# Will this change to a Trainium2 kernel pass its check?

The kernel runs 3 model parts in a row (ast, sdxl, stablelm) on the 8 cores of one Trainium2 chip. It is written with Tile and Bass and kept as a source tree under src/, which a build step joins into one file. The check builds it, runs it in the instruction-level simulator with the race detector on, and compares the outputs with a reference. The source before the change passes.

## The change

~~~diff
--- a/src/ast/attention.py
+++ b/src/ast/attention.py
@@ -1,8 +1,7 @@
-from src.ast.config import CHUNKS, EPS, HEADS, NORM_BANKS, PIECES, WIDTH
-from src.common.dims import ALU
+from src.ast.config import CHUNKS, EPS, HEADS, NORM_BANKS, PIECES
 from src.common.mlp import Norm, share
 from src.common.qkv import GROUPS, Split, kqv
-from src.common.residual import project
+from src.common.residual import project, seed
 def qkv(k, p, i, x, filler, after_own=lambda: None):
     cols = p.cols
     g, b = (lambda c, key=key: p.early.get((key, i), c) for key in ("g_a", "b_a"))
@@ -11,13 +10,15 @@
     kqv(k, p, Split(f"ast{i}", HEADS, CHUNKS, bias=lambda b: cols.by_layer("b_kq", i, b), warm=2), after_own)
 def out(k, p, i):
     nc = k.nc
-    k.dve.wait(nc.vector, p.x_mark)
     k.loaded(f"b_o{i}", nc.vector)
-    m = k.dve.tick(nc.vector.tensor_tensor(p.xb[:, :WIDTH], p.x[:, :WIDTH], p.wide_of("b_o", i), op=ALU.add))
+    tally, mark = p.x_mark
+    tally.wait(nc.vector, mark)
+    bias, banks = p.wide_of("b_o", i), k.arena.banks[4:6]
+    seeds = [seed(k, bank, n, (0, p.x[:, at : at + n], bias[:, at : at + n])) for (_, _, at, n), bank in zip(PIECES, banks)]
     k.stream.window(10, p.got["mix_last"])
-    k.warm(8, k.arena.banks[5])
+    k.warm(7, k.arena.banks[3])
     for name in ("mix", "mix_last"):
         tally, mark = p.got[name]
         tally.wait(nc.tensor, mark)
-    project(k, p, f"ast{i}_o", p.mix_in, CHUNKS, PIECES, k.arena.banks[0:2], m)
+    project(k, p, f"ast{i}_o", p.mix_in, CHUNKS, PIECES, banks, seeds)
 
--- a/src/ast/layer.py
+++ b/src/ast/layer.py
@@ -17,7 +17,7 @@
     def first_steps():
         p.cols.turn(k.arena.banks[6])
         ones_row(k, p.K, slice(0, HEADS.units))
-        p.x_mark = k.dve.tick(nc.vector.tensor_copy(p.x[:, :WIDTH], p.x_in[:]))
+        p.x_mark = k.dve, k.dve.tick(nc.vector.tensor_copy(p.x[:, :WIDTH], p.x_in[:]))
     def clear_rest():
         rest = slice(HEADS.units, 5)
         clear_qk(k, p.Q, p.K, p.V, rest)
@@ -40,7 +40,8 @@
             between = {3 * (n + 1): stage for n, stage in enumerate(stages)}
             mlp(k, p, i, True, lambda: memory.keys_values(k, sdxl), lambda: memory.send(k, sdxl), between)
 def gather(k, p, y0_all):
-    k.dve.wait(k.nc.gpsimd, p.x_mark)
+    tally, mark = p.x_mark
+    tally.wait(k.nc.gpsimd, mark)
     k.exchange.send("y0", lambda me, to: [(p.y0[:, :], y0_all[me * OWN : (me + 1) * OWN, :])] if to == 0 else [])
     k.exchange.got("y0")
 
--- a/src/ast/mlp.py
+++ b/src/ast/mlp.py
@@ -1,7 +1,7 @@
 from src.ast.config import CHUNKS, EPS, NORM_BANKS, OWN_BLOCKS, PIECES
 from src.common.dims import OWN
-from src.common.mlp import Mlp, Norm, biased, hid_ready, hidden, share
-from src.common.residual import add
+from src.common.mlp import Mlp, Norm, hid_ready, hidden, seeds, share
+from src.common.residual import accumulate, settle
 SDXL_WRAP = 512
 GROUPS = (((0,), None), ((1,), "pair"), ((2, 3), "die"))
 def mlp(k, p, i, last, filler, after_share=None, between={}):
@@ -21,18 +21,19 @@
     share(k, p, norm, p.x, filler)
     if after_share:
         after_share()
-    xb_mark = biased(k, p, c)
     hidden(k, p, c, between)
-    others(k, p, i)
-    own(k, p, i, xb_mark, p.y0 if last else p.x, cuts=(SDXL_WRAP,) if last else ())
-def product(k, p, i, slot, bank, at, cols, stop):
+    marks = others(k, p, i, lambda: seeds(k, p, c, PIECES, k.arena.banks[4:6]))
+    own(k, p, i, marks, p.y0 if last else p.x, cuts=(SDXL_WRAP,) if last else ())
+def terms(k, p, i, slot, at, cols):
     w = k.stream.use(f"ast{i}_down")
     for m in range(OWN_BLOCKS):
         hid_ready(k, p, m)
-        lhsT = p.hid[:, m, slot * OWN : (slot + 1) * OWN]
-        ins = k.nc.tensor.matmul(bank.ap[:OWN, :cols], lhsT=lhsT, rhs=w[:, m, at : at + cols], start=m == 0, stop=stop and m == OWN_BLOCKS - 1)
+        yield p.hid[:, m, slot * OWN : (slot + 1) * OWN], w[:, m, at : at + cols]
+def product(k, p, i, slot, bank, at, cols):
+    for m, (lhsT, rhs) in enumerate(terms(k, p, i, slot, at, cols)):
+        ins = k.nc.tensor.matmul(bank.ap[:OWN, :cols], lhsT=lhsT, rhs=rhs, start=m == 0, stop=m == OWN_BLOCKS - 1)
     return ins
-def others(k, p, i):
+def others(k, p, i, seeds):
     nc, ex = k.nc, k.exchange
     engines = ((nc.vector, k.dve), (nc.scalar, k.act))
     for n, slot in enumerate((3, 2, 1)):
@@ -42,7 +43,7 @@
             if n == 0:
                 sent.wait(eng, sent.at)
             bank.claim(nc.tensor)
-            k.pe.wait(eng, k.pe.tick(product(k, p, i, slot, bank, at, cols, True)))
+            k.pe.wait(eng, k.pe.tick(product(k, p, i, slot, bank, at, cols)))
             dst, src = p.part[:, slot - 1, at : at + cols], bank.ap[:OWN, :cols]
             tally.tick(nc.vector.tensor_copy(dst, src) if j == 0 else nc.scalar.copy(dst, src))
             bank.give(tally)
@@ -50,21 +51,23 @@
             tally.wait(nc.gpsimd, tally.at)
         move = [(p.part[:, slot - 1, :], p.sums_in[:, slot - 1, :])]
         ex.send("sum", lambda me, to: move, distances=(slot,), ends=lambda d: f"sum{d}")
-def own(k, p, i, xb_mark, x, cuts):
+        if n == 0:
+            marks = seeds()
+    return marks
+def own(k, p, i, seeds, x, cuts):
     nc, banks = k.nc, k.arena.banks[4:6]
     got = {slot: k.exchange.got(f"sum{slot}") for slot in (3, 2, 1)}
-    for (_, _, at, cols), bank in zip(PIECES, banks):
-        bank.claim(nc.tensor)
-        ins = product(k, p, i, 0, bank, at, cols, False)
+    for (_, _, at, cols), bank, mark in zip(PIECES, banks, seeds):
+        k.dve.wait(nc.tensor, mark)
+        ins = accumulate(k, bank, cols, terms(k, p, i, 0, at, cols))
     k.stream.release(f"ast{i}_down", k.pe.tick(ins))
     k.stream.window((0, 8)[i], *got.values())
     for slot in (3, 2, 1):
         tally, mark = got[slot]
         tally.wait(nc.tensor, mark)
         for (_, _, at, cols), bank in zip(PIECES, banks):
-            rhs = p.sums_in[:, slot - 1, at : at + cols]
-            ins = nc.tensor.matmul(bank.ap[:OWN, :cols], lhsT=k.ident[:OWN, :OWN], rhs=rhs, start=False, stop=slot == 1)
+            ins = accumulate(k, bank, cols, [(k.ident[:OWN, :OWN], p.sums_in[:, slot - 1, at : at + cols])])
             if slot == 1:
-                k.pe.wait(nc.vector, k.pe.tick(ins))
-                p.x_mark = add(k, x, p.xb, bank, at, cols, xb_mark, cuts)
+                k.pe.tick(ins)
+                settle(k, p, x, bank, at, cols, cuts)
 
--- a/src/ast/plan.py
+++ b/src/ast/plan.py
@@ -30,7 +30,6 @@
         a = k.arena
         self.x_in = a.put("x_in", [OWN, WIDTH], BF16, SHARED + SHARED_PLAN["PT1"][0])
         self.x = a.kept("x", [OWN, WIDTH], F32, tag="ast_x")
-        self.xb = a.kept("xb", [OWN, WIDTH], F32, tag="ast_xb")
         self.y0 = a.put("ast_y0", [OWN, WIDTH], BF16, KEPT + KEPT_PLAN["x"][0] + 3072)
         self.wide = a.kept("wide", [OWN, 2 * len(WIDE_KEYS), WIDTH], BF16, tag="ast_wide")
         self.hTq = self.hT_all = a.shared("ast_hT", [P, DIE, CHUNKS, OWN], BF16)
--- a/src/common/arena.py
+++ b/src/common/arena.py
@@ -7,7 +7,7 @@
     cols=(256, 1024),
     wide=(1280, 9216),
     x=(10496, 5120),
-    xb=(15616, 5120),
+    b_down=(15616, 2560),
     xn=(20736, 2560),
     hT=(23296, 1920),
     mix_in=(25216, 1920),
--- a/src/common/mlp.py
+++ b/src/common/mlp.py
@@ -1,5 +1,6 @@
 from src.common.dims import ACTF, ALU, OWN, P
 from src.common.norm import layer_norm
+from src.common.residual import seed
 class Norm:
     def __init__(self, eps, gain, shift, banks, groups, lands_on=(), **layer_norm):
         self.eps, self.gain, self.shift, self.banks = eps, gain, shift, banks
@@ -30,9 +31,11 @@
         ex.send(names[distances[-1]], to_slot, distances=distances, ends=lambda d: names[d])
     for _, name in c.groups[1:]:
         p.got[name] = ex.got(name)
-def biased(k, p, c):
+def seeds(k, p, c, pieces, banks):
     k.loaded(c.wide[0], k.nc.vector)
-    return k.dve.tick(k.nc.vector.tensor_tensor(p.xb[:, : c.width], p.x[:, : c.width], c.wide[1], op=ALU.add))
+    tally, mark = p.x_mark
+    tally.wait(k.nc.vector, mark)
+    return [seed(k, bank, n, (0, p.x[:, at : at + n], c.wide[1][:, at : at + n])) for (_, _, at, n), bank in zip(pieces, banks)]
 def hidden(k, p, c, between={}):
     nc, banks = k.nc, k.arena.banks
     unit, p.hid_marks = 0, {}
--- a/src/common/norm.py
+++ b/src/common/norm.py
@@ -9,6 +9,7 @@
         self.xn_free = []
         self.hT_free = []
         self.measured = 0
+        self.placed = []
     def start(self, k):
         k.pool.tick(k.nc.gpsimd.memset(self.small[:, 7:8], -0.5))
 def measure(k, src, tally, mark):
@@ -43,7 +44,11 @@
     marks = []
     for a, z in ((0, half), (half, blocks)):
         part = slice(a * P, z * P)
+        for at, tally, mark in b.placed:
+            if at < z * P:
+                tally.wait(nc.vector, mark)
         marks.append(k.dve.tick(nc.vector.tensor_scalar(b.xn[:, part], x[:, part], mean, rs, ALU.subtract, ALU.mult)))
+    b.placed = []
     if filler:
         filler()
     turned = []
--- a/src/common/proj.py
+++ /dev/null
@@ -1,6 +0,0 @@
-def tokens_major(k, out, lhs, w, order, col, cols, start=True, stop=True):
-    for n, c in enumerate(order):
-        last = n == len(order) - 1
-        ins = k.nc.tensor.matmul(out, lhsT=lhs[:, c, :], rhs=w[:, c, col : col + cols], start=start and n == 0, stop=stop and last)
-    return ins
-
--- a/src/common/residual.py
+++ b/src/common/residual.py
@@ -1,36 +1,52 @@
-from src.common.dims import ALU, OWN
+from src.common.dims import ALU, F32, OWN, P
 from src.common.norm import measure
-from src.common.proj import tokens_major
-def project(k, p, layer, lhs, chunks, pieces, banks, xb_mark, late=()):
+def seed(k, bank, cols, *sources):
+    nc = k.nc
+    k.dve.wait(nc.tensor, k.idle_mark)
+    bank.claim(nc.tensor)
+    m = k.pe.tick(nc.tensor.matmul(bank.ap[:, :cols], lhsT=k.idle[:, :P], rhs=k.idle[:, :cols], start=True, stop=True))
+    k.pe.wait(nc.vector, m)
+    for at, x, bias in sources:
+        k.dve.tick(nc.vector.tensor_tensor(bank.ap[:OWN, at : at + x.shape[-1]], x, bias, op=ALU.add))
+    return k.dve.at
+def accumulate(k, bank, cols, terms):
+    for lhsT, rhs in terms:
+        ins = k.nc.tensor.matmul(bank.ap[:OWN, :cols], lhsT=lhsT, rhs=rhs, start=False, stop=True, skip_group_check=True)
+    return ins
+def project(k, p, layer, lhs, chunks, pieces, banks, seeds, late=()):
     nc = k.nc
     order = [c for c in range(chunks) if c not in late] + list(late)
     early = len(order) - len(late)
-    def part(piece, bank, numbers):
+    def part(piece, bank, these):
         entry, col, _, cols = piece
         w = k.stream.use(f"{layer}{entry}")
-        if 0 in numbers:
-            bank.claim(nc.tensor)
-        out, these = bank.ap[:OWN, :cols], [order[n] for n in numbers]
-        return tokens_major(k, out, lhs, w, these, col, cols, start=0 in numbers, stop=chunks - 1 in numbers)
+        return accumulate(k, bank, cols, [(lhs[:, c, :], w[:, c, col : col + cols]) for c in these])
     if late:
-        for piece, bank in zip(pieces, banks):
-            part(piece, bank, range(early))
+        for piece, bank, mark in zip(pieces, banks, seeds):
+            k.dve.wait(nc.tensor, mark)
+            part(piece, bank, order[:early])
         tally, mark = p.got["mix_last"]
         tally.wait(nc.tensor, mark)
-    for n, (piece, bank) in enumerate(zip(pieces, banks)):
+    for n, (piece, bank, mark) in enumerate(zip(pieces, banks, seeds)):
         entry, _, at, cols = piece
-        m = k.pe.tick(part(piece, bank, range(early if late else 0, chunks)))
+        k.dve.wait(nc.tensor, mark)
+        m = k.pe.tick(part(piece, bank, order[early if late else 0 :]))
         if n + 1 == len(pieces) or pieces[n + 1][0] != entry:
             k.stream.release(f"{layer}{entry}", m)
-        k.pe.wait(nc.vector, m)
-        p.x_mark = add(k, p.x, p.xb, bank, at, cols, xb_mark)
-def add(k, x, xb, bank, at, cols, xb_mark, cuts=()):
-    k.dve.wait(k.nc.vector, xb_mark)
-    part = slice(at, at + cols)
-    m = k.dve.tick(k.nc.vector.tensor_tensor(x[:, part], bank.ap[:OWN, :cols], xb[:, part], op=ALU.add))
-    bank.give(k.dve)
+        settle(k, p, p.x, bank, at, cols)
+def settle(k, p, x, bank, at, cols, cuts=()):
+    nc, m = k.nc, k.pe.at
     edges = [at] + [c for c in cuts if at < c < at + cols] + [at + cols]
-    for a, z in zip(edges, edges[1:]):
-        measure(k, x[:, a:z], k.dve, m)
-    return m
+    rounded = x.dtype != F32
+    if not rounded:
+        for a, z in zip(edges, edges[1:]):
+            measure(k, bank.ap[:OWN, a - at : z - at], k.pe, m)
+        k.dve.wait(nc.scalar, k.dve.at)
+    k.pe.wait(nc.scalar, m)
+    p.x_mark = k.act, k.act.tick(nc.scalar.copy(x[:, at : at + cols], bank.ap[:OWN, :cols]))
+    bank.give(k.act)
+    k.norm.placed.append((at, *p.x_mark))
+    if rounded:
+        for a, z in zip(edges, edges[1:]):
+            measure(k, x[:, a:z], *p.x_mark)
 
--- a/src/sdxl/cross_attention.py
+++ b/src/sdxl/cross_attention.py
@@ -1,6 +1,6 @@
 from src.common.dims import ACTF, ALU, AXIS, BF16, HEAD, OWN, P, SCALE
 from src.common.norm import layer_norm
-from src.common.residual import project
+from src.common.residual import project, seed
 from src.sdxl.config import CHUNKS, EPS, MEM, NORM_BANKS, PIECES
 GROUPS = ((0, 4), (4, 4), (8, 2))
 V_COLS = HEAD + 1
@@ -8,8 +8,6 @@
     nc, cols = k.nc, p.cols
     g, b = (lambda c: cols.get("g_c", c)), (lambda c: cols.get("b_c", c))
     ready = layer_norm(k, p.x, EPS, NORM_BANKS, g, b, filler=lambda: k.warm(10, k.arena.banks[5]))
-    k.loaded("sdxl_b_co", nc.vector)
-    xb_mark = k.dve.tick(nc.vector.tensor_tensor(p.xb[:], p.x[:], p.wide_of("b_co"), op=ALU.add))
     k.warm(1, k.arena.banks[5])
     for half, bank in enumerate(k.arena.banks[0:2]):
         w = k.stream.use(f"sdxl_cq{half}")
@@ -31,7 +29,6 @@
             p.q2_marks[half, side] = tally, tally.tick(nc.scalar.copy(dst, src[rows]) if side else nc.vector.tensor_copy(dst, src[rows]))
             bank.give(tally)
     k.norm.hT_free = [(k.pe, k.pe.at)]
-    return xb_mark
 def scores(k, p, n):
     nc = k.nc
     bank = k.arena.banks[(0, 6)[n % 2]]
@@ -117,7 +114,7 @@
     p.q2_marks, marks, rows, done = {}, [], [], []
     for name in ("mix", "mix_last"):
         k.exchange.sent(name).wait(nc.vector, k.exchange.sent(name).at)
-    xb_mark = queries(k, p, lambda: marks.extend([scores(k, p, 0), scores(k, p, 1)]))
+    queries(k, p, lambda: marks.extend([scores(k, p, 0), scores(k, p, 1)]))
     k.stream.window(52)
     k.pe.wait(nc.scalar, k.pe.at)
     warm = lambda n: k.warm(n, k.arena.banks[1])
@@ -136,11 +133,15 @@
     divided.append(values(k, p, 1, done[1]))
     turn(k, p, 0, divided[0])
     divided.append(values(k, p, 2, done[2]))
-    warm(1)
+    k.loaded("sdxl_b_co", nc.vector)
+    bias, banks = p.wide_of("b_co"), k.arena.banks[0:4]
+    start = lambda n: seed(k, banks[n], PIECES[n][3], (0, *(t[:, PIECES[n][2] : PIECES[n][2] + PIECES[n][3]] for t in (p.x, bias))))
+    seeds = [start(0)]
     turn(k, p, 1, divided[1])
-    warm(1)
+    seeds += [start(1), start(2)]
     turn(k, p, 2, divided[2])
+    seeds.append(start(3))
     nc.scalar.preload_act_table(ACTF.Gelu_apprx_tanh)
     k.act.wait(nc.tensor, k.act.at)
-    project(k, p, "sdxl_co", p.mix_in, CHUNKS, PIECES, k.arena.banks[0:4], xb_mark)
+    project(k, p, "sdxl_co", p.mix_in, CHUNKS, PIECES, banks, seeds)
 
--- a/src/sdxl/layer.py
+++ b/src/sdxl/layer.py
@@ -19,7 +19,8 @@
     cross(k, p)
     mlp(k, p, after_share, steps)
 def gather(k, p, y1_all):
-    k.dve.wait(k.nc.gpsimd, p.x_mark)
+    tally, mark = p.x_mark
+    tally.wait(k.nc.gpsimd, mark)
     k.exchange.send("y1", lambda me, to: [(p.y1[:, :], y1_all[me * OWN : (me + 1) * OWN, :])] if to == 0 else [])
     k.exchange.got("y1")
 
--- a/src/sdxl/mlp.py
+++ b/src/sdxl/mlp.py
@@ -1,9 +1,10 @@
 from src.common.dims import OWN, P
 from src.common.heads import token_runs
-from src.common.mlp import Mlp, Norm, biased, hid_ready, hidden, share
-from src.common.residual import add
+from src.common.mlp import Mlp, Norm, hid_ready, hidden, seeds, share
+from src.common.residual import accumulate, settle
 from src.sdxl.config import CHUNKS, EPS, NORM_BANKS, OWN_BLOCKS, PIECES
 ORDER = (2, 1, 0)
+SEEDS = {10: (0, 1), 11: (2,), 12: (3,)}
 def mlp(k, p, after_share, steps):
     cols = p.cols
     norm = Norm(
@@ -30,15 +31,14 @@
     k.stream.ahead = 4
     share(k, p, norm, p.x, lambda: k.warm(10, k.arena.banks[5]))
     after_share()
-    xb_mark = biased(k, p, c)
     hidden(k, p, c)
     k.stream.ahead = 5
     k.stream.window(17, (k.pe, k.pe.at))
-    partial(k, p, list(steps))
-    collect(k, p, xb_mark)
-def partial(k, p, steps):
+    marks = partial(k, p, list(steps), lambda n: seeds(k, p, c, PIECES[n : n + 1], k.arena.banks[n : n + 1]))
+    collect(k, p, marks)
+def partial(k, p, steps, seeds):
     nc, banks = k.nc, k.arena.banks
-    n = 0
+    n, marks = 0, []
     for tb in ORDER:
         for _, _, at, cols in PIECES:
             bank = banks[n % 6]
@@ -54,6 +54,8 @@
             tally.tick(nc.vector.tensor_copy(dst, src) if tally is k.dve else nc.scalar.copy(dst, src))
             bank.give(tally)
             n += 1
+            for piece in SEEDS.get(n, ()):
+                marks += seeds(piece)
             count = -(-len(steps) // (12 - n + 1))
             for step in steps[:count]:
                 step()
@@ -65,11 +67,12 @@
                 send_slot(k, p, slot)
     for i in range(2):
         k.stream.release(f"sdxl_down{i}")
+    return marks
 def send_slot(k, p, slot):
     runs = token_runs(0, at=OWN * slot)
     moves = [(p.part[q : q + n, chunk, :], p.sums_in[row : row + n, slot, :]) for row, n, chunk, q in runs]
     k.exchange.send("sums", lambda me, to: moves, distances=(slot,), ends=lambda d: f"sums{d}")
-def collect(k, p, xb_mark):
+def collect(k, p, seeds):
     nc, ex = k.nc, k.exchange
     got = {slot: ex.got(f"sums{slot}") for slot in (3, 2, 1)}
     for tally in (k.dve, k.act):
@@ -79,13 +82,11 @@
         if slot:
             tally, mark = got[slot]
             tally.wait(nc.tensor, mark)
-        for (_, _, at, cols), bank in zip(PIECES, banks):
+        for (_, _, at, cols), bank, mark in zip(PIECES, banks, seeds):
             part = slice(at, at + cols)
-            if slot == 0:
-                bank.claim(nc.tensor)
-            rhs = p.sums_in[:, slot, part] if slot else p.part[:OWN, 0, part]
-            ins = nc.tensor.matmul(bank.ap[:OWN, :cols], lhsT=k.ident[:OWN, :OWN], rhs=rhs, start=slot == 0, stop=slot == 1)
+            k.dve.wait(nc.tensor, mark)
+            ins = accumulate(k, bank, cols, [(k.ident[:OWN, :OWN], p.sums_in[:, slot, part] if slot else p.part[:OWN, 0, part])])
             if slot == 1:
-                k.pe.wait(nc.vector, k.pe.tick(ins))
-                p.x_mark = add(k, p.y1, p.xb, bank, at, cols, xb_mark, cuts=(768,))
+                k.pe.tick(ins)
+                settle(k, p, p.y1, bank, at, cols, cuts=(768,))
 
--- a/src/sdxl/plan.py
+++ b/src/sdxl/plan.py
@@ -27,9 +27,9 @@
         self.got = ast.got
         self.cols = self.columns(k)
         self.x = a.kept("x", [OWN, WIDTH], F32, tag="sdxl_x")
-        self.xb = a.kept("xb", [OWN, WIDTH], F32, tag="sdxl_xb")
         self.y1 = a.kept("x", [OWN, WIDTH], BF16, tag="sdxl_y1")
-        self.wide = a.kept("wide", [OWN, len(WIDE_KEYS), WIDTH], BF16, tag="sdxl_wide")
+        self.wide = a.kept("wide", [OWN, len(WIDE_KEYS) - 1, WIDTH], BF16, tag="sdxl_wide")
+        self.b_down = a.kept("b_down", [OWN, WIDTH], BF16)
         self.hTq, self.h_pair_read = a.shared("sdxl_hTq", [P, DIE, CHUNKS, OWN], BF16), None
         self.Q, self.K, self.V, self.PT, self.mixn, self.mix_in = ast.Q, ast.K, ast.V, ast.PT, ast.mixn, ast.mix_in
         self.maxima = ast.maxima
@@ -54,7 +54,7 @@
         self.part = a.shared("sdxl_part", [P, 3, WIDTH], BF16)
         self.sums_in = a.shared("sums_in", [OWN, 4, WIDTH], BF16)
     def wide_of(self, key):
-        return self.wide[:, WIDE_KEYS.index(key), :]
+        return self.b_down[:] if key == "b_down" else self.wide[:, WIDE_KEYS.index(key), :]
     def columns(self, k):
         parts = [(key, k.ins[f"sdxl_{key}"][:]) for key in COLUMN_KEYS]
         return Columns(k, "sdxl", KEPT + KEPT_PLAN["cols"][0] + 480, parts, SHARED + SHARED_PLAN["scratch"][0] + 512)
--- a/src/sdxl/self_attention.py
+++ b/src/sdxl/self_attention.py
@@ -1,8 +1,7 @@
-from src.common.dims import ALU
 from src.common.mlp import Norm, share
 from src.common.qkv import GROUPS, Split, kqv
-from src.common.residual import project
-from src.sdxl.config import CHUNKS, EPS, HEADS, PIECES, WIDTH, Y0_BANKS
+from src.common.residual import project, seed
+from src.sdxl.config import CHUNKS, EPS, HEADS, PIECES, Y0_BANKS
 WRAP = 768
 def qkv(k, p, y0):
     cols = p.cols
@@ -21,16 +20,19 @@
     kqv(k, p, Split("sdxl", HEADS, CHUNKS))
 def out(k, p, y0):
     nc, ex = k.nc, k.exchange
-    bias = p.wide_of("b_o")
+    bias, banks = p.wide_of("b_o"), k.arena.banks[0:4]
     k.loaded("sdxl_b_o", nc.vector)
-    k.dve.wait(nc.vector, p.x_mark)
-    k.dve.tick(nc.vector.tensor_tensor(p.xb[:, :WRAP], y0[:, :], bias[:, :WRAP], op=ALU.add))
-    m = k.dve.tick(nc.vector.tensor_tensor(p.xb[:, WRAP:], y0[:, : WIDTH - WRAP], bias[:, WRAP:], op=ALU.add))
+    tally, mark = p.x_mark
+    tally.wait(nc.vector, mark)
+    def sources(at, cols):
+        for a, z in ((at, min(at + cols, WRAP)), (max(at, WRAP), at + cols)):
+            if a < z:
+                yield a - at, y0[:, a % WRAP : a % WRAP + z - a], bias[:, a:z]
+    seeds = [seed(k, bank, cols, *sources(at, cols)) for (_, _, at, cols), bank in zip(PIECES, banks)]
     k.stream.ahead = 5
     k.stream.window(52, p.got["mix_last"])
-    k.warm(2, k.arena.banks[5])
     tally, mark = p.got["mix"]
     tally.wait(nc.tensor, mark)
-    ex.sent("y0").wait(nc.vector, ex.sent("y0").at)
-    project(k, p, "sdxl_o", p.mix_in, CHUNKS, PIECES, k.arena.banks[0:4], m, HEADS.late_chunks())
+    ex.sent("y0").wait(nc.scalar, ex.sent("y0").at)
+    project(k, p, "sdxl_o", p.mix_in, CHUNKS, PIECES, banks, seeds, HEADS.late_chunks())
 
~~~

## Review

The diff replaces the kept region xb at 15616 in src/common/arena.py with a shorter b_down, and moves one sdxl bias row there. Which lines of src/ name b_down, xb or the wide tiles, and so place, load or read these bytes?

~~~text
$ grep -rnE 'b_down|\bxb\b|"wide"|wide_of|WIDE_KEYS' src
src/sdxl/self_attention.py:24:    bias = p.wide_of("b_o")
src/sdxl/self_attention.py:27:    k.dve.tick(nc.vector.tensor_tensor(p.xb[:, :WRAP], y0[:, :], bias[:, :WRAP], op=ALU.add))
src/sdxl/self_attention.py:28:    m = k.dve.tick(nc.vector.tensor_tensor(p.xb[:, WRAP:], y0[:, : WIDTH - WRAP], bias[:, WRAP:], op=ALU.add))
src/sdxl/layer.py:16:    p.load_wide(k, ("b_co", "b_down"))
src/sdxl/mlp.py:23:        wide=("sdxl_b_down", p.wide_of("b_down")),
src/sdxl/mlp.py:90:                p.x_mark = add(k, p.y1, p.xb, bank, at, cols, xb_mark, cuts=(768,))
src/sdxl/plan.py:8:WIDE_KEYS = ("b_o", "b_co", "b_down")
src/sdxl/plan.py:30:        self.xb = a.kept("xb", [OWN, WIDTH], F32, tag="sdxl_xb")
src/sdxl/plan.py:32:        self.wide = a.kept("wide", [OWN, len(WIDE_KEYS), WIDTH], BF16, tag="sdxl_wide")
src/sdxl/plan.py:56:    def wide_of(self, key):
src/sdxl/plan.py:57:        return self.wide[:, WIDE_KEYS.index(key), :]
src/sdxl/plan.py:69:            k.side(f"sdxl_{key}", self.wide_of(key), k.ins[f"sdxl_{key}"][:].partition_broadcast(OWN))
src/sdxl/cross_attention.py:12:    xb_mark = k.dve.tick(nc.vector.tensor_tensor(p.xb[:], p.x[:], p.wide_of("b_co"), op=ALU.add))
src/common/arena.py:10:    xb=(15616, 5120),
src/common/mlp.py:35:    return k.dve.tick(k.nc.vector.tensor_tensor(p.xb[:, : c.width], p.x[:, : c.width], c.wide[1], op=ALU.add))
src/common/residual.py:26:        p.x_mark = add(k, p.x, p.xb, bank, at, cols, xb_mark)
src/common/residual.py:27:def add(k, x, xb, bank, at, cols, xb_mark, cuts=()):
src/common/residual.py:30:    m = k.dve.tick(k.nc.vector.tensor_tensor(x[:, part], bank.ap[:OWN, :cols], xb[:, part], op=ALU.add))
src/ast/mlp.py:16:        wide=(f"b_down{i}", p.wide_of("b_down", i)),
src/ast/mlp.py:69:                p.x_mark = add(k, x, p.xb, bank, at, cols, xb_mark, cuts)
src/ast/plan.py:10:WIDE_KEYS = ("b_o", "b_down")
src/ast/plan.py:33:        self.xb = a.kept("xb", [OWN, WIDTH], F32, tag="ast_xb")
src/ast/plan.py:35:        self.wide = a.kept("wide", [OWN, 2 * len(WIDE_KEYS), WIDTH], BF16, tag="ast_wide")
src/ast/plan.py:52:    def wide_of(self, key, layer, cols=WIDTH):
src/ast/plan.py:53:        return self.wide[:, WIDE_KEYS.index(key) * 2 + layer, :cols]
src/ast/plan.py:54:    def load_wide(self, k, i, keys=WIDE_KEYS):
src/ast/plan.py:57:            k.side(f"{key}{i}", self.wide_of(key, i, src.shape[0]), src.partition_broadcast(OWN))
src/ast/plan.py:61:        wide = [Side(f"ast_wide{i}{key}", lambda i=i, key=key: self.load_wide(k, i, (key,)), 1536) for i in range(LAYERS) for key in WIDE_KEYS]
src/ast/attention.py:16:    m = k.dve.tick(nc.vector.tensor_tensor(p.xb[:, :WIDTH], p.x[:, :WIDTH], p.wide_of("b_o", i), op=ALU.add))
src/stablelm/plan.py:35:        self.wk, self.wk_last = a.kept("wide", [P, XN_CHUNKS - 1, OWN_COLS], BF16, tag="lm_wk"), a.kept("onehot", [P, OWN_COLS], BF16, tag="lm_wk9")
~~~

The grep lists b_down, xb and wide in ast and sdxl plans, and src/stablelm/plan.py line 35, which places lm_wk in the wide region. How does src/common/arena.py lay out the kept regions?

~~~text
$ cat -n src/common/arena.py | sed -n '1,80p'
1	from src.common.dims import BANK, BF16, F32, P
2	from src.common.tally import Slot
3	RING = 91 * 1024
4	KEPT = RING
5	KEPT_PLAN = dict(
6	    ident=(0, 256),
7	    cols=(256, 1024),
8	    wide=(1280, 9216),
9	    x=(10496, 5120),
10	    xb=(15616, 5120),
11	    xn=(20736, 2560),
12	    hT=(23296, 1920),
13	    mix_in=(25216, 1920),
14	    stats=(27136, 192),
15	    small=(27328, 64),
16	    nm2=(27392, 64),
17	    nmb=(27456, 64),
18	    recs=(27520, 64),
19	    onehot=(27584, 1024),
20	    nmc=(28608, 64),
21	    nmcT=(28672, 1152),
22	    kvc=(29824, 832),
23	    lm_tables=(30656, 512),
24	    lm_cos=(31168, 384),
25	    lm_sin=(31840, 384),
26	    lm_masks=(32512, 512),
27	    idle=(33024, 1024),
28	    lm_shift=(34048, 32),
29	    token=(34112, 64),
30	)
31	KEPT_BYTES = 34176
32	SHARED = KEPT + KEPT_BYTES
33	SHARED_PLAN = dict(
34	    Q=(0, 3840),
35	    K=(3840, 7680),
36	    V=(11520, 3968),
37	    PT0=(15488, 4608),
38	    PT1=(20096, 4608),
39	    mixT=(24704, 2304),
40	    mixn0=(27008, 384),
41	    mixn1=(27392, 384),
42	    ast_hT=(49920, 4608),
43	    sdxl_hTq=(54528, 7680),
44	    scratch=(30336, 2304),
45	    KTc=(33280, 2560),
46	    Vs=(27776, 2560),
47	    Vc=(35840, 3840),
48	    mem=(57600, 4096),
49	    memT=(62208, 4096),
50	    q2=(7680, 3840),
51	    PTc=(39680, 3840),
52	    mix_tok=(27904, 2560),
53	    hT_all=(49920, 7680),
54	    sdxl_part=(21760, 7680),
55	    ast_hid=(39680, 4608),
56	    ast_part=(44288, 4608),
57	    ast_sums=(62208, 4608),
58	    sums_in=(39680, 10240),
59	    hid=(57600, 7680),
60	    act0=(65280, 768),
61	    act1=(66048, 768),
62	    lm_hT=(0, 3840),
63	    lm_xres=(3840, 2048),
64	    lm_K=(5888, 3072),
65	    lm_V=(8960, 2112),
66	    lm_K_far=(11520, 3072),
67	    lm_V_far=(14592, 2112),
68	    lm_Q=(16704, 3072),
69	    lm_wv=(29440, 10240),
70	    lm_t0=(39680, 768),
71	    lm_t1=(40448, 768),
72	    lm_spun0=(41216, 768),
73	    lm_spun1=(41984, 768),
74	    lm_PT0=(42752, 1344),
75	    lm_PT1=(44096, 1344),
76	    lm_mixT=(45440, 1536),
77	    lm_y=(46976, 2048),
78	    lm_mix_all=(49920, 6144),
79	    lm_tail=(57600, 2048),
80	    lm_raw_k=(57600, 1536),
~~~

The grep gave src/sdxl/plan.py lines 30, 32, 57 and 69 for the tiles and for the load of each bias row, without the lines between. Which tiles does that plan place, and under what wait does a bias load start?

~~~text
$ cat -n src/sdxl/plan.py | sed -n '1,80p'
1	from src.common.arena import KEPT, KEPT_PLAN, SHARED, SHARED_PLAN
2	from src.common.consts import Columns
3	from src.common.dims import BF16, DIE, F32, HEAD, OWN, P, UNIT
4	from src.common.stream import Entry, Side, rows
5	from src.common.tally import Slot
6	from src.sdxl.config import CHUNKS, MEM, MEM_CHUNKS, OWN_BLOCKS, OWN_KV, WIDTH
7	COLUMN_KEYS = ("g_a", "b_a", "g_c", "b_c", "g_m", "b_m", "b_gate", "b_up")
8	WIDE_KEYS = ("b_o", "b_co", "b_down")
9	def halves(k, key):
10	    w = k.ins[f"sdxl_w_{key}"]
11	    return [Entry(f"sdxl_{key}{i}", CHUNKS, rows(w, 0, CHUNKS, 640 * i, 640)) for i in range(2)]
12	def memory_weights(k):
13	    return [Entry(f"sdxl_{key}", MEM_CHUNKS, rows(k.ins[f"sdxl_w_{key}"], 0, MEM_CHUNKS)) for key in ("ck", "cv")]
14	def weights(k):
15	    k_q_v = [rows(k.ins[f"sdxl_w_{key}"], 0, CHUNKS) for key in "kqv"]
16	    out = [Entry("sdxl_kq", CHUNKS, *k_q_v[:2]), Entry("sdxl_v", CHUNKS, k_q_v[2])]
17	    for key in ("o", "cq", "co"):
18	        out += halves(k, key)
19	    for i in range(2):
20	        for key in ("gate", "up"):
21	            out.append(Entry(f"sdxl_{key}{i}", CHUNKS, rows(k.ins[f"sdxl_w_{key}"], 0, CHUNKS, 640 * i, 640)))
22	    out += [Entry(f"sdxl_down{i}", 5, rows(k.ins["sdxl_w_down"], 5 * i, 5)) for i in range(2)]
23	    return out
24	class Plan:
25	    def __init__(self, k, ast):
26	        a = k.arena
27	        self.got = ast.got
28	        self.cols = self.columns(k)
29	        self.x = a.kept("x", [OWN, WIDTH], F32, tag="sdxl_x")
30	        self.xb = a.kept("xb", [OWN, WIDTH], F32, tag="sdxl_xb")
31	        self.y1 = a.kept("x", [OWN, WIDTH], BF16, tag="sdxl_y1")
32	        self.wide = a.kept("wide", [OWN, len(WIDE_KEYS), WIDTH], BF16, tag="sdxl_wide")
33	        self.hTq, self.h_pair_read = a.shared("sdxl_hTq", [P, DIE, CHUNKS, OWN], BF16), None
34	        self.Q, self.K, self.V, self.PT, self.mixn, self.mix_in = ast.Q, ast.K, ast.V, ast.PT, ast.mixn, ast.mix_in
35	        self.maxima = ast.maxima
36	        self.mixT = a.shared("mixT", [P, 3 * UNIT], BF16, tag="sdxl_mixT")
37	        self.mem = a.shared("mem", [MEM, MEM_CHUNKS * P], BF16)
38	        self.memT = a.shared("memT", [P, MEM_CHUNKS, MEM], BF16)
39	        self.k_own = a.kept("kvc", [P, 2, MEM], BF16, tag="k_own")
40	        self.v_own = a.put("v_own", [MEM, OWN_KV], BF16, KEPT + KEPT_PLAN["kvc"][0] + 512)
41	        self.KTc = a.shared("KTc", [P, CHUNKS, MEM], BF16)
42	        self.Vs = a.shared("Vs", [MEM, WIDTH], BF16)
43	        self.Vc = a.shared("Vc", [MEM, 2 * CHUNKS, HEAD + 2], BF16)
44	        self.onehot = a.kept("onehot", [P, 4, P], BF16)
45	        self.q2 = a.shared("q2", [P, CHUNKS, 2, OWN], BF16)
46	        self.nmc = a.kept("nmc", [OWN, 2 * CHUNKS], BF16)
47	        self.nmcT = a.kept("nmcT", [P, 3, 2 * OWN], BF16)
48	        self.PTc = a.shared("PTc", [P, 2 * CHUNKS, OWN], BF16)
49	        self.mix_tok = a.shared("mix_tok", [OWN, 2 * CHUNKS, HEAD], BF16)
50	        self.rec = a.kept("stats", [OWN, 2 * CHUNKS], F32, tag="sdxl_rec")
51	        self.hT_all = a.shared("hT_all", [P, 4, CHUNKS, OWN], BF16)
52	        self.acts = [Slot(a.shared(f"act{i}", [P, UNIT], BF16)[:]) for i in range(2)]
53	        self.hid = a.shared("hid", [P, OWN_BLOCKS, 4 * OWN], BF16)
54	        self.part = a.shared("sdxl_part", [P, 3, WIDTH], BF16)
55	        self.sums_in = a.shared("sums_in", [OWN, 4, WIDTH], BF16)
56	    def wide_of(self, key):
57	        return self.wide[:, WIDE_KEYS.index(key), :]
58	    def columns(self, k):
59	        parts = [(key, k.ins[f"sdxl_{key}"][:]) for key in COLUMN_KEYS]
60	        return Columns(k, "sdxl", KEPT + KEPT_PLAN["cols"][0] + 480, parts, SHARED + SHARED_PLAN["scratch"][0] + 512)
61	    def memory_items(self, k):
62	        return [
63	            Side("mem", lambda: k.side("mem", self.mem[:], k.ins["sdxl_mem"][:, :]), 4096),
64	            *memory_weights(k),
65	        ]
66	    def load_wide(self, k, keys):
67	        k.dve.wait(k.nc.sync, k.dve.at)
68	        for key in keys:
69	            k.side(f"sdxl_{key}", self.wide_of(key), k.ins[f"sdxl_{key}"][:].partition_broadcast(OWN))
~~~

In src/sdxl/plan.py the load waits on the DVE count, and in src/common/arena.py the wide region spans 9216 bytes. src/stablelm/plan.py line 35 puts lm_wk there. Which stablelm tiles lie in wide, x or the old xb bytes?

~~~text
$ cat -n src/stablelm/plan.py | sed -n '1,80p'
1	import numpy as np
2	from src.common.arena import KEPT, KEPT_PLAN, SHARED, SHARED_PLAN
3	from src.common.chip import ARMS, rank_of
4	from src.common.consts import Columns
5	from src.common.dims import ALU, BF16, DIE, F32, HEAD, P
6	from src.common.stream import Entry, rows
7	from src.common.tally import Slot, Tally
8	from src.stablelm.config import CHUNKS, HEADS, LOCAL, NEVER, OUT, OWN, OWN_COLS, PAIRS, PART, POSITIONS, ROTARY, XN_CHUNKS, Y_WIDTH
9	COLUMN_KEYS = ("g_a", "b_a", "b_q", "b_k", "b_v")
10	def weights(k):
11	    half = CHUNKS // 2
12	    return [Entry(f"lm_{key}{i}", half, rows(k.ins[f"stablelm_w_{key}"], half * i, half)) for key in "vkqo" for i in range(2)]
13	def tables():
14	    t = np.zeros((P, 2 * P), np.float32)
15	    for m in range(P):
16	        e = m % HEAD
17	        if e < ROTARY:
18	            t[m + ROTARY, m] = -1.0
19	        elif e < 2 * ROTARY:
20	            t[m - ROTARY, m] = 1.0
21	        t[e % ROTARY if e < 2 * ROTARY else ROTARY, P + m] = 1.0
22	    return t
23	class Plan:
24	    def __init__(self, k, sdxl):
25	        a = k.arena
26	        self.got, self.y1 = sdxl.got, sdxl.y1
27	        self.cols = self.columns(k)
28	        self.tables = a.kept("lm_tables", [P, 2 * P], BF16)
29	        self.cos, self.sin = a.kept("lm_cos", [P, LOCAL], BF16), a.kept("lm_sin", [P, LOCAL], BF16)
30	        self.masks = a.kept("lm_masks", [P, 2, P], BF16)
31	        self.hT = a.kept("hT", [P, XN_CHUNKS, OWN], BF16, tag="lm_hT_own")
32	        self.shift, self.bias = a.kept("lm_shift", [P, CHUNKS], BF16), a.kept("nmcT", [P, 3 * PAIRS], F32, tag="lm_bias")
33	        self.bias_marks, self.times = {}, {}
34	        self.wv = a.shared("lm_wv", [P, XN_CHUNKS, OWN_COLS], BF16)
35	        self.wk, self.wk_last = a.kept("wide", [P, XN_CHUNKS - 1, OWN_COLS], BF16, tag="lm_wk"), a.kept("onehot", [P, OWN_COLS], BF16, tag="lm_wk9")
36	        self.hT_all = a.shared("lm_hT", [P, DIE, XN_CHUNKS, OWN], BF16)
37	        self.xres = a.shared("lm_xres", [P, 2, OWN_COLS], BF16)
38	        self.mix_all = a.shared("lm_mix_all", [P, DIE, PAIRS, LOCAL], BF16)
39	        self.K_far, self.V_far = a.shared("lm_K_far", [P, HEADS, LOCAL], BF16), a.shared("lm_V_far", [P, 2, HEADS, HEAD + 2], BF16)
40	        self.K, self.Q = (a.shared(n, [P, HEADS, LOCAL], BF16) for n in ("lm_K", "lm_Q"))
41	        self.V = a.shared("lm_V", [P, 2, HEADS, HEAD + 2], BF16)
42	        self.raw = {n: a.shared(f"lm_raw_{n}", [P, PAIRS, LOCAL], BF16) for n in ("q", "k")}
43	        self.turned = [a.shared(f"lm_t{i}", [P, LOCAL], F32) for i in range(2)]
44	        self.spun = [a.shared(f"lm_spun{i}", [P, LOCAL], F32) for i in range(2)]
45	        self.vT = a.shared("lm_vT", [P, PAIRS, LOCAL], BF16)
46	        self.mix = a.shared("lm_mix", [P, 2, HEADS, HEAD], BF16)
47	        self.PT = [Slot(a.shared(f"lm_PT{i}", [P, 7 * PART], BF16)[:]) for i in range(2)]
48	        self.mixT = a.shared("lm_mixT", [P, PAIRS, LOCAL], BF16)
49	        self.x_odd = a.shared("lm_x_odd", [OWN, Y_WIDTH], BF16)
50	        self.y = a.shared("lm_y", [P, 2, OWN_COLS], BF16)
51	        self.tail = a.shared("lm_tail", [HEAD, OWN_COLS], F32)
52	        self.nmb, self.recs = a.kept("nmb", [P, HEADS, 2], BF16, tag="lm_nmb"), sdxl.maxima[2]
53	        self.rows = [k.nc.dram_tensor(f"y2_{t}", [n, cols], BF16) for t, (_, n, cols) in enumerate(OUT)]
54	        scratch = SHARED + SHARED_PLAN["scratch"][0] + 1024
55	        self.angles = a.put("lm_angles", [P, 2, 3, ROTARY], BF16, scratch)
56	        self.anglesT = a.put("lm_anglesT", [32, 2, POSITIONS], BF16, scratch + 192)
57	    def columns(self, k):
58	        parts = [(key, k.ins[f"stablelm_{key}"][:]) for key in COLUMN_KEYS]
59	        return Columns(k, "lm", KEPT + KEPT_PLAN["cols"][0] + 832, parts, SHARED + SHARED_PLAN["scratch"][0] + 768)
60	    def load_angles(self, k, queue):
61	        for i, key in enumerate(("cos", "sin")):
62	            src = k.ins[f"stablelm_{key}"]
63	            k.side("lm_angles", self.angles[:, i, 0:2, :], src[0 : 2 * P, :].rearrange("(c p) f -> p c f", p=P), queue)
64	            k.side("lm_angles", self.angles[: POSITIONS - 2 * P, i, 2, :], src[2 * P :, :], queue)
65	    def load_table(self, k):
66	        table = k.nc.inline_tensor(tables(), name="lm_table")
67	        k.loads["lm_table"] = Tally(k.tc, "load_lm_table")
68	        k.loads["lm_table"].tick(k.nc.gpsimd.dma_start(out=self.tables[:], in_=table[:]), 16)
69	def constants(k, p, bank_a, bank_b):
70	    nc, pool = k.nc, nc_pool(k)
71	    def columns():
72	        p.cols.turn(bank_b)
73	        first = p.cols.first["b_a"]
74	        p.shift_mark = k.dve.tick(nc.vector.tensor_copy(p.shift[:], p.cols.cols[:, first : first + CHUNKS]))
75	        for t, value in ((p.cos, 0.0), (p.sin, 0.0), (p.anglesT, 1.0)):
76	            k.dve.tick(nc.vector.memset(t[:], value))
77	        k.dve.wait(nc.vector, k.dve.at)
78	        pool(lambda: nc.gpsimd.memset(p.masks[:], 0.0))
79	        for i, sign in ((0, 1), (1, -1)):
80	            pool(
~~~

The grep for wide named src/stablelm/plan.py line 35 for tiles lm_wk and lm_wk9. The bias row b_down is now read late, inside partial in src/sdxl/mlp.py. Where are wk, wk_last and KEPT_PLAN offsets used?

~~~text
$ grep -rnE '\bwk\b|wk_last|KEPT_PLAN|load_wide|idle_mark|\.idle\b|x_mark' src
src/sdxl/self_attention.py:26:    k.dve.wait(nc.vector, p.x_mark)
src/sdxl/layer.py:9:def attention(k, p, y0, x_mark, gather):
src/sdxl/layer.py:10:    p.x_mark = x_mark
src/sdxl/layer.py:16:    p.load_wide(k, ("b_co", "b_down"))
src/sdxl/layer.py:22:    k.dve.wait(k.nc.gpsimd, p.x_mark)
src/sdxl/mlp.py:90:                p.x_mark = add(k, p.y1, p.xb, bank, at, cols, xb_mark, cuts=(768,))
src/sdxl/plan.py:1:from src.common.arena import KEPT, KEPT_PLAN, SHARED, SHARED_PLAN
src/sdxl/plan.py:40:        self.v_own = a.put("v_own", [MEM, OWN_KV], BF16, KEPT + KEPT_PLAN["kvc"][0] + 512)
src/sdxl/plan.py:60:        return Columns(k, "sdxl", KEPT + KEPT_PLAN["cols"][0] + 480, parts, SHARED + SHARED_PLAN["scratch"][0] + 512)
src/sdxl/plan.py:66:    def load_wide(self, k, keys):
src/schedule.py:47:        sdxl.attention(k, s, a.y0, a.x_mark, lambda: ast.gather(k, a, y0_all))
src/common/arena.py:5:KEPT_PLAN = dict(
src/common/arena.py:103:        off, size = KEPT_PLAN[name]
src/common/core.py:16:        self.idle = self.arena.kept("idle", [P, 512], BF16)
src/common/core.py:21:        self.dve.tick(self.nc.vector.memset(self.idle[:], 0.0))
src/common/core.py:22:        self.idle_mark = self.dve.at
src/common/core.py:27:        self.dve.wait(nc.tensor, self.idle_mark)
src/common/core.py:30:            nc.tensor.matmul(bank.ap[:, :cols], lhsT=self.idle[:, :P], rhs=self.idle[:, :cols], start=True, stop=True)
src/common/residual.py:26:        p.x_mark = add(k, p.x, p.xb, bank, at, cols, xb_mark)
src/ast/layer.py:20:        p.x_mark = k.dve.tick(nc.vector.tensor_copy(p.x[:, :WIDTH], p.x_in[:]))
src/ast/layer.py:36:            sdxl.load_wide(k, ("b_o",))
src/ast/layer.py:43:    k.dve.wait(k.nc.gpsimd, p.x_mark)
src/ast/mlp.py:69:                p.x_mark = add(k, x, p.xb, bank, at, cols, xb_mark, cuts)
src/ast/plan.py:3:from src.common.arena import KEPT, KEPT_PLAN, SHARED, SHARED_PLAN
src/ast/plan.py:14:    return Columns(k, "ast_early", KEPT + KEPT_PLAN["cols"][0], parts, SHARED + SHARED_PLAN["scratch"][0])
src/ast/plan.py:20:    return Columns(k, "ast", KEPT + KEPT_PLAN["cols"][0] + 96, parts, SHARED + SHARED_PLAN["scratch"][0] + 256)
src/ast/plan.py:34:        self.y0 = a.put("ast_y0", [OWN, WIDTH], BF16, KEPT + KEPT_PLAN["x"][0] + 3072)
src/ast/plan.py:54:    def load_wide(self, k, i, keys=WIDE_KEYS):
src/ast/plan.py:61:        wide = [Side(f"ast_wide{i}{key}", lambda i=i, key=key: self.load_wide(k, i, (key,)), 1536) for i in range(LAYERS) for key in WIDE_KEYS]
src/ast/attention.py:14:    k.dve.wait(nc.vector, p.x_mark)
src/stablelm/plan.py:2:from src.common.arena import KEPT, KEPT_PLAN, SHARED, SHARED_PLAN
src/stablelm/plan.py:35:        self.wk, self.wk_last = a.kept("wide", [P, XN_CHUNKS - 1, OWN_COLS], BF16, tag="lm_wk"), a.kept("onehot", [P, OWN_COLS], BF16, tag="lm_wk9")
src/stablelm/plan.py:59:        return Columns(k, "lm", KEPT + KEPT_PLAN["cols"][0] + 832, parts, SHARED + SHARED_PLAN["scratch"][0] + 768)
src/stablelm/weights.py:11:        return p.wk[:, c, :] if c < p.wk.shape[1] else p.wk_last[:]
~~~

Only lm_wk fills the whole wide region, 9 chunks at 1280; none of the printed stablelm tiles lies at 15616, and src/stablelm/weights.py line 11 picks its chunk. What waits stand before the writes into lm_wk and lm_wk9?

~~~text
$ cat -n src/stablelm/weights.py | sed -n '1,70p'
1	from src.common.dims import ACTF, ALU, P
2	from src.stablelm.config import CHUNKS, PAIRS, XN_CHUNKS
3	NAMES = ("q", "k", "v")
4	HALF = CHUNKS // 2
5	def chunk(k, name, c, eng=None):
6	    return k.stream.use(f"lm_{name}{c // HALF}", eng)[:, c % HALF, :]
7	def scaled(k, p, name, c):
8	    if name == "v":
9	        return p.wv[:, c, :]
10	    if name == "k":
11	        return p.wk[:, c, :] if c < p.wk.shape[1] else p.wk_last[:]
12	    return chunk(k, name, c)
13	def biases(k, p, name, bank):
14	    nc, at = k.nc, PAIRS * NAMES.index(name)
15	    k.dve.wait(nc.tensor, p.shift_mark)
16	    if not p.bias_marks:
17	        bank.claim(nc.tensor)
18	    for b in range(PAIRS):
19	        for c in range(CHUNKS):
20	            lhsT = chunk(k, name, c)[:, b * P : (b + 1) * P]
21	            ins = nc.tensor.matmul(bank.ap[:, at + b : at + b + 1], lhsT=lhsT, rhs=p.shift[:, c : c + 1], start=c == 0, stop=c == CHUNKS - 1)
22	    p.bias_marks[name] = k.pe.tick(ins)
23	def add_biases(k, p, bank):
24	    nc, first = k.nc, p.cols.first["b_q"]
25	    k.pe.wait(nc.vector, max(p.bias_marks.values()))
26	    n = PAIRS * len(NAMES)
27	    p.bias_mark = k.dve.tick(nc.vector.tensor_tensor(p.bias[:], bank.ap[:, :n], p.cols.cols[:, first : first + n], op=ALU.add))
28	    bank.give(k.dve)
29	def gain(p, c):
30	    return p.cols.get("g_a", c)
31	def times(k, p, name, c, on_act=False):
32	    nc, eng = k.nc, k.nc.scalar if on_act else k.nc.vector
33	    w, out = chunk(k, name, c, eng), scaled(k, p, name, c)
34	    if name == "q":
35	        k.pe.wait(eng, p.bias_marks[name])
36	    if on_act:
37	        p.times[name, c] = k.act, k.act.tick(nc.scalar.activation(out, w, ACTF.Identity, scale=gain(p, c)))
38	    else:
39	        p.times[name, c] = k.dve, k.dve.tick(nc.vector.tensor_scalar(out, w, gain(p, c), None, ALU.mult))
40	def fold(k, p, name, c):
41	    V, again, out = k.nc.vector, chunk(k, name, c + XN_CHUNKS, k.nc.vector), scaled(k, p, name, c)
42	    tally, mark = p.times[name, c]
43	    tally.wait(V, mark)
44	    if name == "q":
45	        k.pe.wait(V, p.bias_marks[name])
46	    k.dve.tick(V.scalar_tensor_tensor(out, again, gain(p, c + XN_CHUNKS), out, ALU.mult, ALU.add))
47	def steps(k, p, name):
48	    out = [lambda c=c: times(k, p, name, c) for c in range(XN_CHUNKS)]
49	    return out + [lambda c=c: fold(k, p, name, c) for c in range(CHUNKS - XN_CHUNKS)]
~~~

The layout lines showed offsets but neither the bank objects nor how kept tiles are allocated. Hazards to weigh: b_down overwritten early, bank seeds left unclaimed or shared, a missing x wait. What do kept and put do in src/common/arena.py?

~~~text
$ cat -n src/common/arena.py | sed -n '80,150p'
80	    lm_raw_k=(57600, 1536),
81	    lm_raw_q=(59136, 1536),
82	    lm_vT=(60672, 1536),
83	    lm_mix=(62208, 2048),
84	    lm_x_odd=(64256, 2560),
85	)
86	SHARED_BYTES = 66816
87	TOTAL = SHARED + SHARED_BYTES
88	class Arena:
89	    def __init__(self, nc):
90	        self.nc = nc
91	        base = nc.alloc_sbuf_tensor("arena", [P, TOTAL // 4], F32)
92	        self.start = nc.sbuf_base - TOTAL if nc.sbuf_base >= TOTAL else 0
93	        self.base = base
94	        self.placed = []
95	        self.ring = self.put("ring", [P, RING // 2], BF16, 0)
96	        self.psum = nc.alloc_psum_tensor("psum", [P, 8, BANK], F32)
97	        self.banks = [Slot(self.psum[:, i, :]) for i in range(8)]
98	    def put(self, name, shape, dtype, offset):
99	        t = self.nc.alloc_sbuf_tensor_at(name, list(shape), dtype, offset=self.start + offset)
100	        self.placed.append(t)
101	        return t
102	    def kept(self, name, shape, dtype, tag=None):
103	        off, size = KEPT_PLAN[name]
104	        return self._fit(tag or name, shape, dtype, KEPT + off, size)
105	    def shared(self, name, shape, dtype, tag=None):
106	        off, size = SHARED_PLAN[name]
107	        return self._fit(tag or name, shape, dtype, SHARED + off, size)
108	    def _fit(self, name, shape, dtype, offset, size):
109	        need = (2 if dtype == BF16 else 4)
110	        for n in shape[1:]:
111	            need *= n
112	        assert need <= size, (name, shape, need, size)
113	        return self.put(name, shape, dtype, offset)
~~~

The grep gave src/sdxl/layer.py lines 9, 10, 16 and 22 with load_wide and the x_mark handoff. In what order are load_wide, cross and mlp issued?

~~~text
$ cat -n src/sdxl/layer.py | sed -n '1,30p'
1	from src.common.attend import attend
2	from src.common.consts import zero_row
3	from src.common.dims import OWN
4	from src.sdxl import memory
5	from src.sdxl.config import HEADS
6	from src.sdxl.cross_attention import cross
7	from src.sdxl.mlp import mlp
8	from src.sdxl.self_attention import out, qkv
9	def attention(k, p, y0, x_mark, gather):
10	    p.x_mark = x_mark
11	    p.ones = zero_row(k, p.Q)
12	    qkv(k, p, y0)
13	    gather()
14	    attend(k, p, HEADS, window=39, before=lambda: memory.spread_values(k, p), gelu=False)
15	def rest(k, p, y0, after_share, steps):
16	    p.load_wide(k, ("b_co", "b_down"))
17	    memory.clear_q2(k, p)
18	    out(k, p, y0)
19	    cross(k, p)
20	    mlp(k, p, after_share, steps)
21	def gather(k, p, y1_all):
22	    k.dve.wait(k.nc.gpsimd, p.x_mark)
23	    k.exchange.send("y1", lambda me, to: [(p.y1[:, :], y1_all[me * OWN : (me + 1) * OWN, :])] if to == 0 else [])
24	    k.exchange.got("y1")
~~~

load_wide precedes out, cross and mlp, so b_co and b_down wait on every DVE tick issued up to that call; lm_wk ends at 10496, below b_down at 15616. Between seed and settle, a write other than those of accumulate would spoil a seeded bank: which lines of src/ pick banks?

~~~text
$ grep -rnE 'banks\[|banks = |bank = |NORM_BANKS =|Y0_BANKS =|^PIECES =|tokens_major|biased' src
src/sdxl/self_attention.py:18:    share(k, p, norm, y0, lambda: k.warm(10, k.arena.banks[1]), buffer=p.hTq)
src/sdxl/self_attention.py:19:    k.warm(1, k.arena.banks[5])
src/sdxl/self_attention.py:31:    k.warm(2, k.arena.banks[5])
src/sdxl/self_attention.py:35:    project(k, p, "sdxl_o", p.mix_in, CHUNKS, PIECES, k.arena.banks[0:4], m, HEADS.late_chunks())
src/sdxl/config.py:8:NORM_BANKS = ((0, 3, False), (3, 5, True), (5, 8, False), (8, 10, True))
src/sdxl/config.py:9:Y0_BANKS = ((0, 2, False), (2, 3, True), (3, 4, False), (4, 6, True))
src/sdxl/config.py:12:PIECES = tuple((str(i // 2), 320 * (i % 2), 320 * i, 320) for i in range(4))
src/sdxl/mlp.py:3:from src.common.mlp import Mlp, Norm, biased, hid_ready, hidden, share
src/sdxl/mlp.py:31:    share(k, p, norm, p.x, lambda: k.warm(10, k.arena.banks[5]))
src/sdxl/mlp.py:33:    xb_mark = biased(k, p, c)
src/sdxl/mlp.py:40:    nc, banks = k.nc, k.arena.banks
src/sdxl/mlp.py:44:            bank = banks[n % 6]
src/sdxl/mlp.py:77:    banks = k.arena.banks[0:4]
src/sdxl/memory.py:18:    nc, banks = k.nc, k.arena.banks
src/sdxl/memory.py:21:        bank = banks[4 + h]
src/sdxl/memory.py:36:    nc, bank = k.nc, k.arena.banks[4]
src/sdxl/memory.py:52:    nc, bank = k.nc, k.arena.banks[5]
src/sdxl/cross_attention.py:10:    ready = layer_norm(k, p.x, EPS, NORM_BANKS, g, b, filler=lambda: k.warm(10, k.arena.banks[5]))
src/sdxl/cross_attention.py:13:    k.warm(1, k.arena.banks[5])
src/sdxl/cross_attention.py:14:    for half, bank in enumerate(k.arena.banks[0:2]):
src/sdxl/cross_attention.py:37:    bank = k.arena.banks[(0, 6)[n % 2]]
src/sdxl/cross_attention.py:52:    nc, bank = k.nc, k.arena.banks[7]
src/sdxl/cross_attention.py:70:        bank = k.arena.banks[2 + half]
src/sdxl/cross_attention.py:86:        bank = k.arena.banks[4 + half]
src/sdxl/cross_attention.py:102:    nc, bank = k.nc, k.arena.banks[6]
src/sdxl/cross_attention.py:123:    warm = lambda n: k.warm(n, k.arena.banks[1])
src/sdxl/cross_attention.py:145:    project(k, p, "sdxl_co", p.mix_in, CHUNKS, PIECES, k.arena.banks[0:4], xb_mark)
src/schedule.py:40:            k.warm(10, k.arena.banks[5])
src/schedule.py:45:        stages = [lambda: s.cols.turn(k.arena.banks[6]), *lm_plan.constants(k, q, *k.arena.banks[6:8])]
src/common/proj.py:1:def tokens_major(k, out, lhs, w, order, col, cols, start=True, stop=True):
src/common/norm.py:50:    banks = [k.arena.banks[i] for i in (6, 7, 4, 3)]
src/common/arena.py:97:        self.banks = [Slot(self.psum[:, i, :]) for i in range(8)]
src/common/mlp.py:5:        self.eps, self.gain, self.shift, self.banks = eps, gain, shift, banks
src/common/mlp.py:33:def biased(k, p, c):
src/common/mlp.py:37:    nc, banks = k.nc, k.arena.banks
src/common/mlp.py:40:    k.warm(1, banks[5])
src/common/mlp.py:46:            bank = banks[len(names) * m + i]
src/common/mlp.py:71:                bank = banks[(len(names) * unit + i) % 6]
src/common/attend.py:34:        self.s_banks, self.t_banks, self.a_bank, self.r_bank = b[0:2], [b[2:4], b[4:6]], b[6], b[7]
src/common/attend.py:35:        self.turn_bank = Slot(self.r_bank.ap[:HEAD])
(89 lines in all)
~~~

The capped list shows cross banks 0 to 3 reached at lines 14, 37 and 70, and bank 6 at line 102, but not which function holds each nor the ast lines. Does values or turn use banks 0 to 3 after a seed starts?

~~~text
$ cat -n src/sdxl/cross_attention.py | sed -n '66,145p'
66	    first, count = GROUPS[g]
67	    k.act.wait(nc.tensor, mark)
68	    marks = []
69	    for half in range(count // 2):
70	        bank = k.arena.banks[2 + half]
71	        bank.claim(nc.tensor)
72	        for j in range(2):
73	            pair = first + 2 * half + j
74	            out = bank.ap[:, j * 2 * OWN : (j + 1) * 2 * OWN]
75	            nc.tensor.matmul(out, lhsT=p.KTc[:, pair, :], rhs=p.q2[:, pair].rearrange("p s n -> p (s n)"), start=True, stop=False)
76	            ins = nc.tensor.matmul(out, lhsT=p.onehot[:, pair - first, :], rhs=p.nmcT[:, g, :], start=False, stop=True)
77	        k.pe.wait(nc.scalar, k.pe.tick(ins))
78	        dst = p.PTc[:, 2 * first + 4 * half : 2 * first + 4 * half + 4, :].rearrange("p h n -> p (h n)")
79	        marks.append(k.act.tick(nc.scalar.activation(dst, bank.ap[:, : 4 * OWN], ACTF.Exp, scale=SCALE)))
80	        bank.give(k.act)
81	    return marks
82	def values(k, p, g, marks):
83	    nc = k.nc
84	    first, count = GROUPS[g]
85	    for half in range(count // 2):
86	        bank = k.arena.banks[4 + half]
87	        k.act.wait(nc.tensor, marks[half])
88	        bank.claim(nc.tensor)
89	        heads = slice(2 * first + 4 * half, 2 * first + 4 * half + 4)
90	        for j in range(4):
91	            h = heads.start + j
92	            ins = nc.tensor.matmul(bank.ap[:OWN, j * V_COLS : (j + 1) * V_COLS], lhsT=p.PTc[:, h, :], rhs=p.Vc[:, h, :V_COLS], start=True, stop=True)
93	        k.pe.wait(nc.vector, k.pe.tick(ins))
94	        src = bank.ap[:OWN, : 4 * V_COLS].rearrange("t (j e) -> t j e", j=4)
95	        rec = p.rec[:, heads]
96	        k.dve.wait(nc.vector, k.dve.tick(nc.vector.reciprocal(rec, src[:, :, HEAD])))
97	        wide = rec.unsqueeze(2).to_broadcast([OWN, 4, HEAD])
98	        k.dve.tick(nc.vector.tensor_tensor(p.mix_tok[:, heads, :], src[:, :, :HEAD], wide, op=ALU.mult))
99	        bank.give(k.dve)
100	    return k.dve.at
101	def turn(k, p, g, mark):
102	    nc, bank = k.nc, k.arena.banks[6]
103	    first, count = GROUPS[g]
104	    k.dve.wait(nc.tensor, mark)
105	    bank.claim(nc.tensor)
106	    out = bank.ap.bitcast(BF16)
107	    for j in range(count):
108	        src = p.mix_tok[:, 2 * (first + j) : 2 * (first + j) + 2, :].rearrange("t h e -> t (h e)")
109	        ins = nc.tensor.transpose(out[:, j * OWN : (j + 1) * OWN], src, k.ident[:OWN, :OWN])
110	    k.pe.wait(nc.scalar, k.pe.tick(ins))
111	    src = out[:, : count * OWN].rearrange("e (j t) -> e j t", j=count)
112	    k.act.tick(nc.scalar.copy(p.mix_in[:, first : first + count, :], src))
113	    bank.give(k.act)
114	def cross(k, p):
115	    nc = k.nc
116	    k.pool.wait(nc.tensor, k.pool.at)
117	    p.q2_marks, marks, rows, done = {}, [], [], []
118	    for name in ("mix", "mix_last"):
119	        k.exchange.sent(name).wait(nc.vector, k.exchange.sent(name).at)
120	    xb_mark = queries(k, p, lambda: marks.extend([scores(k, p, 0), scores(k, p, 1)]))
121	    k.stream.window(52)
122	    k.pe.wait(nc.scalar, k.pe.at)
123	    warm = lambda n: k.warm(n, k.arena.banks[1])
124	    rows.append(maxima(k, p, 0, marks[1]))
125	    marks += [scores(k, p, 2), scores(k, p, 3)]
126	    done.append(probs(k, p, 0, rows[0]))
127	    marks.append(scores(k, p, 4))
128	    rows.append(maxima(k, p, 1, marks[3]))
129	    warm(1)
130	    done.append(probs(k, p, 1, rows[1]))
131	    k.dve.wait(nc.tensor, p.spread)
132	    divided = [values(k, p, 0, done[0])]
133	    rows.append(maxima(k, p, 2, marks[4]))
134	    warm(1)
135	    done.append(probs(k, p, 2, rows[2]))
136	    divided.append(values(k, p, 1, done[1]))
137	    turn(k, p, 0, divided[0])
138	    divided.append(values(k, p, 2, done[2]))
139	    warm(1)
140	    turn(k, p, 1, divided[1])
141	    warm(1)
142	    turn(k, p, 2, divided[2])
143	    nc.scalar.preload_act_table(ACTF.Gelu_apprx_tanh)
144	    k.act.wait(nc.tensor, k.act.at)
145	    project(k, p, "sdxl_co", p.mix_in, CHUNKS, PIECES, k.arena.banks[0:4], xb_mark)
~~~

The capped list did not reach src/ast/mlp.py, whose others now seeds banks 4 and 5 after its first slot while two more slots follow. Which bank does each slot of others take, and do the later slots reach banks 4 or 5?

~~~text
$ cat -n src/ast/mlp.py | sed -n '1,70p'
1	from src.ast.config import CHUNKS, EPS, NORM_BANKS, OWN_BLOCKS, PIECES
2	from src.common.dims import OWN
3	from src.common.mlp import Mlp, Norm, biased, hid_ready, hidden, share
4	from src.common.residual import add
5	SDXL_WRAP = 512
6	GROUPS = (((0,), None), ((1,), "pair"), ((2, 3), "die"))
7	def mlp(k, p, i, last, filler, after_share=None, between={}):
8	    cols = p.cols
9	    norm = Norm(EPS, lambda c: cols.get(("g_m", i), c), lambda c: cols.get(("b_m", i), c), NORM_BANKS, GROUPS)
10	    c = Mlp(
11	        f"ast{i}",
12	        CHUNKS,
13	        OWN_BLOCKS,
14	        gated=False,
15	        bias=lambda name, m: cols.get(("b_up", i), m),
16	        wide=(f"b_down{i}", p.wide_of("b_down", i)),
17	        norm=norm,
18	        entry=lambda name, m: (f"ast{i}_up", m, m == OWN_BLOCKS - 1),
19	        windows=dict(die=(16, 14)[i]),
20	    )
21	    share(k, p, norm, p.x, filler)
22	    if after_share:
23	        after_share()
24	    xb_mark = biased(k, p, c)
25	    hidden(k, p, c, between)
26	    others(k, p, i)
27	    own(k, p, i, xb_mark, p.y0 if last else p.x, cuts=(SDXL_WRAP,) if last else ())
28	def product(k, p, i, slot, bank, at, cols, stop):
29	    w = k.stream.use(f"ast{i}_down")
30	    for m in range(OWN_BLOCKS):
31	        hid_ready(k, p, m)
32	        lhsT = p.hid[:, m, slot * OWN : (slot + 1) * OWN]
33	        ins = k.nc.tensor.matmul(bank.ap[:OWN, :cols], lhsT=lhsT, rhs=w[:, m, at : at + cols], start=m == 0, stop=stop and m == OWN_BLOCKS - 1)
34	    return ins
35	def others(k, p, i):
36	    nc, ex = k.nc, k.exchange
37	    engines = ((nc.vector, k.dve), (nc.scalar, k.act))
38	    for n, slot in enumerate((3, 2, 1)):
39	        for j, (_, _, at, cols) in enumerate(PIECES):
40	            bank, (eng, tally) = k.arena.banks[(2 * n + j) % 4], engines[j]
41	            sent = ex.sent("sum")
42	            if n == 0:
43	                sent.wait(eng, sent.at)
44	            bank.claim(nc.tensor)
45	            k.pe.wait(eng, k.pe.tick(product(k, p, i, slot, bank, at, cols, True)))
46	            dst, src = p.part[:, slot - 1, at : at + cols], bank.ap[:OWN, :cols]
47	            tally.tick(nc.vector.tensor_copy(dst, src) if j == 0 else nc.scalar.copy(dst, src))
48	            bank.give(tally)
49	        for tally in (k.dve, k.act):
50	            tally.wait(nc.gpsimd, tally.at)
51	        move = [(p.part[:, slot - 1, :], p.sums_in[:, slot - 1, :])]
52	        ex.send("sum", lambda me, to: move, distances=(slot,), ends=lambda d: f"sum{d}")
53	def own(k, p, i, xb_mark, x, cuts):
54	    nc, banks = k.nc, k.arena.banks[4:6]
55	    got = {slot: k.exchange.got(f"sum{slot}") for slot in (3, 2, 1)}
56	    for (_, _, at, cols), bank in zip(PIECES, banks):
57	        bank.claim(nc.tensor)
58	        ins = product(k, p, i, 0, bank, at, cols, False)
59	    k.stream.release(f"ast{i}_down", k.pe.tick(ins))
60	    k.stream.window((0, 8)[i], *got.values())
61	    for slot in (3, 2, 1):
62	        tally, mark = got[slot]
63	        tally.wait(nc.tensor, mark)
64	        for (_, _, at, cols), bank in zip(PIECES, banks):
65	            rhs = p.sums_in[:, slot - 1, at : at + cols]
66	            ins = nc.tensor.matmul(bank.ap[:OWN, :cols], lhsT=k.ident[:OWN, :OWN], rhs=rhs, start=False, stop=slot == 1)
67	            if slot == 1:
68	                k.pe.wait(nc.vector, k.pe.tick(ins))
69	                p.x_mark = add(k, x, p.xb, bank, at, cols, xb_mark, cuts)
~~~

others takes (2n+j) mod 4, so banks 4 and 5 stay clear of its three slots; values holds banks 4 and 5, turn holds 6. Which steps and after_share does src/schedule.py, named in the x_mark grep, hand to sdxl while seeds are live?

~~~text
$ cat -n src/schedule.py | sed -n '14,73p'
14	from src.stablelm import plan as lm_plan
15	from src.stablelm.output import stores
16	def run(tc, ins, outs):
17	    nc = tc.nc
18	    k = Core(tc, ins, outs)
19	    k.norm = NormBuffers(k)
20	    y0_all = nc.dram_tensor("y0_all", [TOKENS, 768], BF16)
21	    y1_all = nc.dram_tensor("y1_all", [TOKENS, 1280], BF16)
22	    a = ast_plan.Plan(k)
23	    s = sdxl_plan.Plan(k, a)
24	    q = lm_plan.Plan(k, s)
25	    rows_out = stores(q, outs[2])
26	    def late():
27	        hand_over(k, y0_all, "y0", ranks=(0,))
28	        hand_over(k, y1_all, "y1", ranks=(0,))
29	    with section(k, "first", apart=(y0_all, y1_all), late=late):
30	        k.stream.add(stream_order(k, a, s, q))
31	        k.stream.window(9)
32	        a.early.load(nc.scalar)
33	        a.cols.load(nc.scalar)
34	        q.load_table(k)
35	        k.start_warm()
36	        identity(k)
37	        k.norm.start(k)
38	        memory.constants(k, s)
39	        def warm():
40	            k.warm(10, k.arena.banks[5])
41	        def more_loads():
42	            s.cols.load(nc.sync)
43	            q.cols.load(nc.sync)
44	            q.load_angles(k, nc.sync)
45	        stages = [lambda: s.cols.turn(k.arena.banks[6]), *lm_plan.constants(k, q, *k.arena.banks[6:8])]
46	        ast.run(k, a, warm, more_loads, stages, s)
47	        sdxl.attention(k, s, a.y0, a.x_mark, lambda: ast.gather(k, a, y0_all))
48	        sdxl.rest(k, s, a.y0, lambda: lm.clear(k, q), lm.in_mlp(k, q))
49	        lm.norm(k, q)
50	        sdxl.gather(k, s, y1_all)
51	        lm.project(k, q)
52	    store(tc, outs[1][:, :], y1_all[:TOKENS, :])
53	    store(tc, outs[0][:, :], y0_all[:TOKENS, :])
54	    with section(k, "lm", apart=q.rows):
55	        lm.attend(k, q)
56	        for t, _, _ in rows_out:
57	            hand_over(k, q.rows[t], f"lm_y{t}", ranks=(0,), eng=nc.gpsimd if t % 2 else nc.scalar)
58	        k.exchange.drain()
59	    for t, rows, out in rows_out:
60	        store(tc, out, rows, nc.sync if t < 2 else nc.scalar)
61	    print("loads outside the windows:", k.stream.late)
62	def stream_order(k, a, s, q):
63	    return a.items(k, s.memory_items(k)) + sdxl_plan.weights(k) + lm_plan.weights(k)
64	def store(tc, out, src, queue=None):
65	    engines = [mybir.EngineType.SP] + [mybir.EngineType.Activation] * (queue is tc.nc.scalar)
66	    for arm in tc.SwitchCoreId(engines):
67	        if rank_of(arm) == 0:
68	            (queue or tc.nc.sync).dma_start(out=out, in_=src)
~~~

src/schedule.py line 48 hands lm.clear and lm.in_mlp to sdxl.rest, which passes them on to its mlp after cross; those lines do not show which banks in_mlp uses. The check is to settle what stays open: warm, claim, layer_norm and accumulation over vector-written PSUM.

## Verdict

1. The change drops xb: DVE adds residual and bias into PSUM, matmuls accumulate there, and ACT copies the result into x, y0 or y1.
2. Placement: lm_wk is 9 chunks in wide, KEPT 1280 to 10496. It would cover the bias row that sdxl now reads late. b_down moves to 15616, with 2560 of the 5120 bytes xb had, ending before xn at 20736. b_co stays in wide, but cross reads it before mlp receives in_mlp (src/sdxl/layer.py lines 18 to 20).
3. x overwrites: formerly DVE order; now the PE waits for the DVE seed and ACT waits for the PE. Settling into float32 x also makes ACT wait for DVE, covering y0 bytes under sdxl x; the y0 send wait moves to ACT.
4. x reads: measure takes PSUM, or waits for ACT; xn waits through placed; the ast, sdxl self-attention and mlp seeds and both gathers wait on the new pair, while the cross seeds follow that part's xn on DVE.
5. Banks: ast others uses 0 to 3, seeds 4 and 5. Sdxl partial has finished with 0 to 3 after ten products, as n mod 6 leaves 4 and 5. Cross values uses 4 and 5, turn 6; later warms on bank 1 are removed.
6. The heaviest risk is b_down against lm_wk; separate bytes close it. Open, likely harmless: banks used by in_mlp, warm on bank 3, claim itself, the unread layer_norm code, and PE accumulation over DVE-written PSUM.

Forecast: passes.

## The check

~~~text
tile_stack_ast_sdxl_stablelm.py: 37 modules, 2493 lines
Relative error of output 0 in the simulator: 3.975e-03
Relative error of output 1 in the simulator: 4.801e-03
Relative error of output 2 in the simulator: 5.088e-03
1 passed
~~~

## What the pass rests on

The check passed, which leaves open why; bytes of b_down against lm_wk weigh most. Which steps does in_mlp return, and in what order do its writers of lm_wk run against the sdxl seeds?

~~~text
$ grep -rnE 'in_mlp|steps\(|on_act|times\(|fold\(|XN_CHUNKS =|OWN_COLS =|^CHUNKS =|OWN_COLS,|CHUNKS, ' src/stablelm
src/stablelm/config.py:2:CHUNKS = 16
src/stablelm/config.py:3:XN_CHUNKS = 10
src/stablelm/config.py:8:OWN_COLS = 512
src/stablelm/output.py:2:from src.stablelm.config import OUT, OWN_COLS, PAIRS, ROWS
src/stablelm/layer.py:5:from src.stablelm.config import CHUNKS, NEVER, PART, XN_CHUNKS
src/stablelm/layer.py:29:def in_mlp(k, p):
src/stablelm/layer.py:33:    return [step for name in ("v", "k") for step in [*steps(k, p, name), lambda name=name: done(name)]]
src/stablelm/layer.py:48:        times(k, p, "q", c, on_act=c % 5 < 2)
src/stablelm/layer.py:50:        fold(k, p, "q", c)
src/stablelm/inputs.py:5:from src.stablelm.config import EPS, OWN, OWN_COLS, Y_WIDTH
src/stablelm/plan.py:8:from src.stablelm.config import CHUNKS, HEADS, LOCAL, NEVER, OUT, OWN, OWN_COLS, PAIRS, PART, POSITIONS, ROTARY, XN_CHUNKS, Y_WIDTH
src/stablelm/plan.py:31:        self.hT = a.kept("hT", [P, XN_CHUNKS, OWN], BF16, tag="lm_hT_own")
src/stablelm/plan.py:34:        self.wv = a.shared("lm_wv", [P, XN_CHUNKS, OWN_COLS], BF16)
src/stablelm/plan.py:36:        self.hT_all = a.shared("lm_hT", [P, DIE, XN_CHUNKS, OWN], BF16)
src/stablelm/attention.py:5:CHUNKS = ((0, 0), (LOCAL, PART), (288, 0), (480, 0))
src/stablelm/weights.py:2:from src.stablelm.config import CHUNKS, PAIRS, XN_CHUNKS
src/stablelm/weights.py:31:def times(k, p, name, c, on_act=False):
src/stablelm/weights.py:32:    nc, eng = k.nc, k.nc.scalar if on_act else k.nc.vector
src/stablelm/weights.py:36:    if on_act:
src/stablelm/weights.py:40:def fold(k, p, name, c):
src/stablelm/weights.py:41:    V, again, out = k.nc.vector, chunk(k, name, c + XN_CHUNKS, k.nc.vector), scaled(k, p, name, c)
src/stablelm/weights.py:47:def steps(k, p, name):
src/stablelm/weights.py:48:    out = [lambda c=c: times(k, p, name, c) for c in range(XN_CHUNKS)]
src/stablelm/weights.py:49:    return out + [lambda c=c: fold(k, p, name, c) for c in range(CHUNKS - XN_CHUNKS)]
~~~

in_mlp returns 17 v steps, then 17 k steps, with the ten times writes leading each; partial takes 3 after each of the first ten products and 2 after each of the last two, so 27 steps run by nine products, before the seeds at ten. Does reading b_down from inside wide, as before the change, fail the check?

The separate bytes of b_down at KEPT offset 15616 keep the row alive until sdxl mlp seeds its banks. Put back at offset 5120 inside wide, b_down shares bytes 5120 to 7680 with chunks 5 to 7 of lm_wk. DVE writes these chunks in the k times steps, before the first seeds after the tenth product. The seeds should then read bytes last written through lm_wk, so the simulator should report a conflicting read; otherwise output 1 should be wrong.

~~~diff
--- a/src/sdxl/plan.py
+++ b/src/sdxl/plan.py
@@ -29,7 +29,7 @@
         self.x = a.kept("x", [OWN, WIDTH], F32, tag="sdxl_x")
         self.y1 = a.kept("x", [OWN, WIDTH], BF16, tag="sdxl_y1")
         self.wide = a.kept("wide", [OWN, len(WIDE_KEYS) - 1, WIDTH], BF16, tag="sdxl_wide")
-        self.b_down = a.kept("b_down", [OWN, WIDTH], BF16)
+        self.b_down = a.put("b_down", [OWN, WIDTH], BF16, KEPT + KEPT_PLAN["wide"][0] + 5120)
         self.hTq, self.h_pair_read = a.shared("sdxl_hTq", [P, DIE, CHUNKS, OWN], BF16), None
         self.Q, self.K, self.V, self.PT, self.mixn, self.mix_in = ast.Q, ast.K, ast.V, ast.PT, ast.mixn, ast.mix_in
         self.maxima = ast.maxima
~~~

The bad read should be a DVE seed in src/common/residual.py, called from sdxl mlp, reading b_down where lm_wk was written last, likely with a message of potentially conflicting tensors.

~~~text
tile_stack_ast_sdxl_stablelm.py: 37 modules, 2493 lines
E   concourse.bass_interp.WorkerRaceCondition: Worker process crashed during simulation: 1 (exit code 1), 2 (exit code 1), 3 (exit code 1), 4 (exit code 1), 5 (exit code 1), 6 (exit code 1), 7 (exit code 1), 8 (exit code 1)
E   Worker 1 raised bass_rust.RaceCondition: Single-core race (core 0)
E   READ(timed_kernel/b_down_131) without proper synchronization with prior op WRITE(timed_kernel/lm_wk_164) which is DVE instruction #356, but this READ is only synchronized with DVE instructions through #351.
E   Prior Instruction I-16401 : DVE TensorScalarPtr out=[dt.bfloat16@timed_kernel/lm_wk_164_set+2560:[[4608, 128], [1, 512]]] in=[dt.bfloat16@timed_kernel/ring_94_set+2560:[[46592, 128], [1, 512]], dt.float32@timed_kernel/lm_cols_155_set+5:[[44, 128], [1, 1]]] op0=AluOpType.mult reverse0=False op1=AluOpType.bypass reverse1=False apply_transpose=False is_tensor_scalar_addr=False is_scalar_tensor_tensor=False is_tensor_tensor_scan=False negate_second_output=False  update:S[dve_done]++1 layer=timed_kernel
E   Current Instruction I-16699 : DVE TensorTensor wait:S[pe_done]>=397 out=[dt.float32@psum_set:[[4096, 96], [1, 320]]] in=[dt.float32@timed_kernel/sdxl_x_128_set:[[1280, 96], [1, 320]], dt.bfloat16@timed_kernel/b_down_131_set:[[1280, 96], [1, 320]]] op=AluOpType.add  update:S[dve_done]++1 layer=timed_kernel
E   Prior WRITE AP: PhysicalAccessPattern(ap=[[4608, 128], [1, 512]], offset=2560, dtype=dt.bfloat16, dynamic_ap_info=None, memref='timed_kernel/lm_wk_164', memsetref='timed_kernel/lm_wk_164_set', shape_register=None, bass_ap=None)
E   Current READ AP: PhysicalAccessPattern(ap=[[1280, 96], [1, 320]], offset=0, dtype=dt.bfloat16, dynamic_ap_info=None, memref='timed_kernel/b_down_131', memsetref='timed_kernel/b_down_131_set', shape_register=None, bass_ap=None)
E   Shadow view of prior WRITE:2098
E   Shadow view of current READ:2111
E   Prior Instruction Traceback:
E     File "test_sim_stack_ast_sdxl_stablelm.py", line 1161, in test_tile_stack_ast_sdxl_stablelm
E       _rtest()
E     File "test_sim_stack_ast_sdxl_stablelm.py", line 867, in test_tile_stack_ast_sdxl_stablelm
E       _ret = tile_stack_ast_sdxl_stablelm_kernel(tc, ins, outs)
E     File "src/main.py:35, in tile_stack_ast_sdxl_stablelm_kernel
E       schedule__run(tc, ins, outs)
E     File "src/schedule.py:48, in schedule__run
E       sdxl_layer__rest(k, s, a.y0, lambda: stablelm_layer__clear(k, q), stablelm_layer__in_mlp(k, q))
E     File "src/sdxl/layer.py:20, in sdxl_layer__rest
E       sdxl_mlp__mlp(k, p, after_share, steps)
E     File "src/sdxl/mlp.py:37, in sdxl_mlp__mlp
E       marks = sdxl_mlp__partial(k, p, list(steps), lambda n: common_mlp__seeds(k, p, c, sdxl_config__PIECES[n : n + 1], k.arena.banks[n : n + 1]))
E     File "src/sdxl/mlp.py:61, in sdxl_mlp__partial
E       step()
E     File "src/stablelm/weights.py:48, in <lambda>
E       out = [lambda c=c: stablelm_weights__times(k, p, name, c) for c in range(stablelm_config__XN_CHUNKS)]
E     File "src/stablelm/weights.py:39, in stablelm_weights__times
E       p.times[name, c] = k.dve, k.dve.tick(nc.vector.tensor_scalar(out, w, stablelm_weights__gain(p, c), None, common_dims__ALU.mult))
E   Current Instruction Traceback:
E     File "test_sim_stack_ast_sdxl_stablelm.py", line 1161, in test_tile_stack_ast_sdxl_stablelm
E       _rtest()
E     File "test_sim_stack_ast_sdxl_stablelm.py", line 867, in test_tile_stack_ast_sdxl_stablelm
E       _ret = tile_stack_ast_sdxl_stablelm_kernel(tc, ins, outs)
E     File "src/main.py:35, in tile_stack_ast_sdxl_stablelm_kernel
E       schedule__run(tc, ins, outs)
E     File "src/schedule.py:48, in schedule__run
E       sdxl_layer__rest(k, s, a.y0, lambda: stablelm_layer__clear(k, q), stablelm_layer__in_mlp(k, q))
E     File "src/sdxl/layer.py:20, in sdxl_layer__rest
E       sdxl_mlp__mlp(k, p, after_share, steps)
E     File "src/sdxl/mlp.py:37, in sdxl_mlp__mlp
...
E     File "src/common/residual.py:10, in common_residual__seed
E       k.dve.tick(nc.vector.tensor_tensor(bank.ap[:common_dims__OWN, at : at + x.shape[-1]], x, bias, op=common_dims__ALU.add))
E   caused by RuntimeError: in instruction I-16699: OpDebugInfo(OpDebugInfoData { op_name: None, tensorizer_id: None, filename: Some("tile_stack_ast_sdxl_stablelm.py"), lineno: Some(743), bass_funcname: Some("common_residual__seed"), kernel_name: Some("test_tile_stack_ast_sdxl_stablelm:timed_kernel"), 
E   (The other workers' errors are in this exception's `raised`, and on stderr.)
1 failed
~~~

## Why

The change moves the sdxl mlp's read of `b_down` from before `hidden` into `partial`, where the first seeds are issued after the k `times` writes of `lm_wk`. In `src/common/arena.py`, `b_down` now lies at 15616, outside the `wide` region that `lm_wk` fills from 1280 to 10496, and that version passed. With `b_down` put back inside `wide` at 5120, the race detector raised RaceCondition: the DVE read in `seed` met the DVE write of `lm_wk` chunk 5. The runs isolate this placement, not the bank, PSUM or `placed` choices.

The try slipped on the kind of failure: it expected a conflicting read or a wrong output 1, but the read was synchronized with DVE instructions only through 351, and the write was 356.

Reading `b_down` before the `lm_wk` writes held in shared bytes; reading it after them held in separate bytes and failed in shared ones.

Read before the verdict: src/common/arena.py:1-80, src/sdxl/plan.py:1-80, src/stablelm/plan.py:1-80, src/stablelm/weights.py:1-70, src/common/arena.py:80-150, src/sdxl/layer.py:1-30, src/sdxl/cross_attention.py:66-145, src/ast/mlp.py:1-70, src/schedule.py:14-73.
